# Will this change to a Trainium2 kernel pass its check?

The kernel runs 3 model parts in a row (qformer, siglip, santa) on the 8 cores of one Trainium2 chip. It is written with Tile and Bass and kept as a source tree under src/, which a build step joins into one file. The check builds it, runs it in the instruction-level simulator with the race detector on, and compares the outputs with a reference. The source before the change passes.

## The change

~~~diff
--- a/src/common/consts.py
+++ b/src/common/consts.py
@@ -1,17 +1,20 @@
+from concourse import mybir
 import ml_dtypes
 import numpy as np
 from src.common.arena import BF, F32
 class Consts:
     def __init__(self, k, put):
-        self.id32, self.ident = put("id32", [128, 128], F32), put("ident", [128, 128], BF)
-        self.ones = put("ones", [128, 128], BF)
+        self.ones, self.ident = put("ones", [128, 128], BF), put("ident", [128, 128], BF)
         self.epses = put("epses", [128, 2], F32)
-    def tables(self, nc):
+    def identity(self, k, s, ones):
+        s.pool.wait(ones)
+        how = dict(pattern=[[1, 128]], base=0, channel_multiplier=-1, compare_op=mybir.AluOpType.is_equal, fill=0.0)
+        s.pool.did(k.nc.gpsimd.affine_select(out=self.ident[:], in_=self.ones[:], **how))
+    def masks(self, nc):
         rows = np.zeros((8, 128), np.float32)
         rows[0::2, :64] = 1.0
         rows[1::2, 64:] = 1.0
-        half = nc.inline_tensor(rows.astype(ml_dtypes.bfloat16), name="half")
-        return nc.inline_tensor(np.eye(128, dtype=np.float32), name="eye"), half
+        return nc.inline_tensor(rows.astype(ml_dtypes.bfloat16), name="half")
     def fill(self, k, s):
         nc, pool = k.nc, s.pool
         for view, value in ((self.epses[:, 0:1], 1e-5), (self.epses[:, 1:2], 1e-6)):
--- a/src/common/setup.py
+++ b/src/common/setup.py
@@ -3,21 +3,15 @@
 from src.qformer import load as qformer_load
 def setup(k, p):
     nc, c, act, sp, take = k.nc, k.consts, k.nc.scalar, k.nc.sync, k.stream.take
-    eye, half = c.tables(nc)
+    half = c.masks(nc)
     with Section(k, "tokens") as s:
-        sem = take()
-        act.dma_start(out=c.id32[:], in_=eye[:, :]).then_inc(sem, 16)
-        s.counted(sem, 16, c.id32)
-        a = s.dve.did(nc.vector.memset(c.ones[:], 1.0))
-        b = s.dve.did(nc.vector.memset(k.warm.source[:], 1.0))
-        s.hand(c.ones, a)
-        s.hand(k.warm.source, b)
-        nc.vector.wait_ge(sem, 16)
-        s.dve.did(nc.vector.tensor_copy(c.ident[:], c.id32[:]))
-        for t, queue, (view, source) in zip(p.x_nat, (act, act, sp), qformer_load.tokens(k, p)):
+        for t, (view, source) in zip(p.x_nat, qformer_load.tokens(k, p)):
             sem = take()
-            queue.dma_start(out=view, in_=source).then_inc(sem, 16)
+            act.dma_start(out=view, in_=source).then_inc(sem, 16)
             s.counted(sem, 16, t)
+        ones = s.dve.did(nc.vector.memset(c.ones[:], 1.0))
+        s.dve.did(nc.vector.memset(k.warm.source[:], 1.0))
+        c.identity(k, s, ones)
     k.act_pid = act.partition_id()
     for t, view, source in qformer_load.value_weights(k, p):
         k.stream.load(t, (view, source), queue=act)
--- a/src/qformer/load.py
+++ b/src/qformer/load.py
@@ -33,7 +33,7 @@
     return [(p.w_v, p.w_v[:], blocks(k, "w_v")[:, :, own]), (p.row_v, p.row_v[:], k.ins["qformer_b_v"][own].unsqueeze(0))]
 def first(k, p, st):
     x = k.ins["qformer_x"]
-    src = k.ins["qformer_mem"].rearrange("(t p) f -> p t f", p=128)
+    src = k.ins["qformer_mem"].rearrange("(p t) f -> p t f", t=4)
     for t, cols in zip(p.mem_nat, (slice(0, 768), slice(768, 1408))):
         st.load(t, (t[:], src[:, :, cols]))
     st.load(p.x_own, (p.x_own[0:12, :], x[bass.ds(k.pid * 12, 12), :]), (p.x_own[12:32, :], x[bass.ds(k.pid * 20 + 96, 20), :]))
--- a/src/qformer/self_attention.py
+++ b/src/qformer/self_attention.py
@@ -31,10 +31,11 @@
     return keys, units, values, made
 def run(k, s, p, work, beside):
     keys, units, values, made = work
+    values(0)
     units = [(p.qz[:, u, :], p.kT_self[:], [keys, *units[u]]) for u in range(3)]
     groups = heads.whole(lambda t: p.v_self[:, t, :])
     nothing = lambda s: None
-    fill = [nothing, lambda s: values(0), lambda s: values(1), nothing, beside]
+    fill = [nothing, lambda s: values(1), nothing, nothing, beside]
     a = attend(k, s, units, 2, (groups, made), SCALE, SELF, k.attn.views(3, 2), heads.finish(k, s, p), fill)
     s.hand(p.mix_give, a)
 
--- a/src/schedule.py
+++ b/src/schedule.py
@@ -66,30 +66,30 @@
         k.x = Exchanges(k, names, [*p.shared(), *s.shared(), *t.shared(), k.y0_all, k.y1_all])
         setup(k, p)
         qformer_load.first(k, p, st)
+        qformer_load.later_vectors(k, k.stack3)
+        more_vectors(k, "vectors3", k.nc.sync, k.stack3)
+        extra = [*siglip_load.vectors(k, k.stack4), *santa_load.vectors(k, t, k.stack4)]
+        more_vectors(k, "vectors4", k.nc.sync, k.stack4, extra)
         qformer.self_half(k, p)
         st.after(p.mix_got[0])
         qformer_load.cross(k, p, st)
-        qformer_load.later_vectors(k, k.stack3)
-        more_vectors(k, "vectors3", k.nc.sync, k.stack3)
         qformer.first_out(k, p)
         qformer.cross_queries(k, p)
         st.after(p.x[0].all[-1])
         qformer_load.late(k, p, st)
         qformer_load.ffn_weights(k, p, st)
+        santa_load.loads(k, t, st, ("w_k",))
+        siglip_load.out_rest(k, st)
         qformer.cross_half(k, p)
-        extra = [*siglip_load.vectors(k, k.stack4), *santa_load.vectors(k, t, k.stack4)]
-        more_vectors(k, "vectors4", k.nc.sync, k.stack4, extra)
-        siglip_load.out_rest(k, st)
-        santa_load.loads(k, t, st, ("w_k",))
         qformer.second_out(k, p)
         st.after(p.x[1].all[-1])
         siglip_load.loads(k, s, st)
-        siglip_load.up_rest(k, s, st)
         qformer.ffn(k, p)
         pack(k, s)
         st.after(p.y.got[1])
         siglip_load.out_weights(k, s, st, slice(0, 4))
         siglip_load.down_rest(k, s, st)
+        siglip_load.up_rest(k, s, st)
         between(k, p, s)
         st.after(s.x[0].all[1])
         siglip_load.out_weights(k, s, st, slice(4, 8))
@@ -98,12 +98,12 @@
         natural(k, "y0_rows", p.y0T, p.y0, 6, (3,))
         st.after(s.mix_got)
         siglip_load.down_weights(k, s, st)
-        santa_load.loads(k, t, st, ("w_v",))
         siglip.out(k, s)
         st.after(s.x[1].all[1])
         santa_load.cache(k, "k_past", t.k_nat, st)
         for i in range(2):
             santa_load.half(k, st, "w_q", t.w_q, i)
+        santa_load.loads(k, t, st, ("w_v",))
         send(k, "y0", k.y0_all, p.y0, behind=s.x[1].all[1])
         siglip.ffn(k, s)
         santa.turn_keys(k, t)
~~~

## Review

Nothing has been printed yet beyond the change itself. The change touches constants, setup, the memory load layout, self attention order and the schedule. How does src/schedule.py order the loads, tiles and sections before the change?

~~~text
$ cat -n src/schedule.py | sed -n '1,80p'
1	from src.common.arena import BF, Arena
2	from src.common.attend import Scratch
3	from src.common.consts import Consts
4	from src.common.exchange import SP, Exchanges
5	from src.common.lines import Section
6	from src.common.norm import Norm
7	from src.common.rows_out import natural, send, store
8	from src.common.setup import more_vectors, setup
9	from src.common.stream import Stream
10	from src.common.warm import Warm
11	from src.common.vectors import Columns, Stack
12	from src.qformer import layer as qformer
13	from src.qformer import load as qformer_load
14	from src.qformer.plan import Plan as QformerPlan
15	from src.santa import layer as santa
16	from src.santa import load as santa_load
17	from src.santa import residual as santa_residual
18	from src.santa.plan import Plan as SantaPlan
19	from src.siglip import layer as siglip
20	from src.siglip import load as siglip_load
21	from src.siglip import residual as siglip_residual
22	from src.siglip.pack import pack
23	from src.siglip.plan import Plan as SiglipPlan
24	class Memory:
25	    def __init__(self, a):
26	        self.kept = a.region("kept", 25 * 1024)
27	        self.early = a.region("early", 43520)
28	        self.outs = a.region("outs", 24576)
29	        self.siglip = a.region("siglip", 29120)
30	        self.siglip_out = a.region("siglip_out", 20736)
31	        self.work = a.region("work", 62 * 1024)
32	        self.last = self.work.again(36 * 1024)
33	class State:
34	    def __init__(self, tc, ins, outs):
35	        self.tc, self.nc, self.ins, self.outs = tc, tc.nc, ins, outs
36	        self.arena = Arena(self.nc)
37	        self.memory = m = Memory(self.arena)
38	        put = m.kept.put
39	        self.sems = {n: tc.alloc_semaphore("line_" + n) for n in ("pe", "act", "dve", "pool")}
40	        self.consts, self.norm, self.attn = Consts(self, put), Norm(put), Scratch(put)
41	        self.stack, self.stack2, self.stack3, self.stack4 = (Stack(put, f"stack{i}", n) for i, n in enumerate((3, 21, 47, 100)))
42	        columns = Columns(self.stack, self.stack2, self.stack3, self.stack4)
43	        self.col, self.wide, self.cols, self.col16 = columns.col, columns.wide, columns.cols, columns.col16
44	        self.stream, self.warm = Stream(self), Warm(put, BF)
45	        self.y0_all = self.nc.dram_tensor("y0_all", [256, 768], BF)
46	        self.y1_all = self.nc.dram_tensor("y1_all", [256, 1152], BF)
47	        self.v_rows = self.nc.dram_tensor("v_rows", [12, 128], BF)
48	        self.w_rest = self.nc.dram_tensor("w_rest", [128, 1152], BF)
49	def between(k, p, s):
50	    with Section(k, "q_end") as sec:
51	        a = qformer.close(k, sec, p)
52	        siglip_residual.enter(k, sec, s, p.y0T, a)
53	    s.x[0].send(k)
54	def last(k, s, t):
55	    with Section(k, "s_end") as sec:
56	        santa_residual.enter(k, sec, t, s.y1T, siglip.close(k, sec, s))
57	    t.h.send(k)
58	    k.x.scatter("t_res", t.res_got[:], t.res_give[:].rearrange("p (s f) -> p s f", s=8))
59	def run(tc, ins, outs):
60	    k = State(tc, ins, outs)
61	    m, st = k.memory, k.stream
62	    p, s, t = QformerPlan(m), SiglipPlan(m), SantaPlan(m)
63	    with tc.manual_schedule():
64	        halves = [*p.x, p.y, *s.x, s.y, t.h]
65	        names = ["k", "v", "mix0", "mix1", "y0", "s_mix", "y1", "t_res", "t_q", "t_mix", "t_y", *[n for h in halves for n in h.names()]]
66	        k.x = Exchanges(k, names, [*p.shared(), *s.shared(), *t.shared(), k.y0_all, k.y1_all])
67	        setup(k, p)
68	        qformer_load.first(k, p, st)
69	        qformer.self_half(k, p)
70	        st.after(p.mix_got[0])
71	        qformer_load.cross(k, p, st)
72	        qformer_load.later_vectors(k, k.stack3)
73	        more_vectors(k, "vectors3", k.nc.sync, k.stack3)
74	        qformer.first_out(k, p)
75	        qformer.cross_queries(k, p)
76	        st.after(p.x[0].all[-1])
77	        qformer_load.late(k, p, st)
78	        qformer_load.ffn_weights(k, p, st)
79	        qformer.cross_half(k, p)
80	        extra = [*siglip_load.vectors(k, k.stack4), *santa_load.vectors(k, t, k.stack4)]
~~~

The schedule lines show that sections come from src/common/lines.py. The removed hand calls in setup depend on it. What do Section, hand, counted, did and wait emit in src/common/lines.py?

~~~text
$ cat -n src/common/lines.py | sed -n '1,80p'
1	import re
2	class Line:
3	    def __init__(self, engine, sem):
4	        self.engine, self.sem, self.n = engine, sem, 0
5	    def did(self, ins):
6	        ins.then_inc(self.sem, 1)
7	        self.n += 1
8	        return self, self.n
9	    def wait(self, *marks):
10	        for line, n in marks:
11	            self.engine.wait_ge(line.sem, n)
12	    def touch(self, *places):
13	        for place in places:
14	            first = [slice(0, 1)] * (len(place.shape) - 1) + [slice(0, 2)]
15	            self.did(self.engine.memzero(place[tuple(first)]))
16	        self.settle()
17	    def settle(self):
18	        if self.n:
19	            self.engine.wait_ge(self.sem, self.n)
20	class Section:
21	    def __init__(self, k, name):
22	        self.k, self.name, self.done, self.handed = k, name, {}, set()
23	        nc = k.nc
24	        engines = {"pe": nc.tensor, "act": nc.scalar, "dve": nc.vector, "pool": nc.gpsimd}
25	        self.pe, self.act, self.dve, self.pool = (Line(e, k.sems[n]) for n, e in engines.items())
26	        self.lines = self.pe, self.act, self.dve, self.pool
27	    def hand(self, tensor, *marks):
28	        tensor = self.k.arena.psum[tensor] if isinstance(tensor, int) else tensor
29	        for line, n in marks:
30	            self.done.setdefault((line.sem, n), []).append(tensor[:])
31	        self.handed.add(tensor.name)
32	    def counted(self, sem, total, *tensors):
33	        self.done[(sem, total)] = [t[:] for t in tensors]
34	        self.handed.update(t.name for t in tensors)
35	    def __enter__(self):
36	        self.guard = self.k.tc.tile_critical(name=self.name, done=self.done)
37	        self.guard.__enter__()
38	        return self
39	    def __exit__(self, kind, value, trace):
40	        if kind is None:
41	            tensors = self.k.arena.tensors
42	            for line in self.lines:
43	                if not line.n:
44	                    continue
45	                body = " ".join(str(i) for i in self.k.nc.cur_bb.bb.instructions if str(i.engine) == str(line.engine.engine))
46	                named = dict.fromkeys(re.findall(r"sym_ap\(([^)]*)\)", body))
47	                rest = [tensors[n][:] for n in named if n in tensors and n not in self.handed]
48	                self.done.setdefault((line.sem, line.n), []).extend(rest)
49	        return self.guard.__exit__(kind, value, trace)
~~~

Lines.py showed that unhanded tensors that an engine's instructions name join that engine's last mark. Self attention is changed by running values(0) before attend. What engines, PSUM banks and marks do values and the following units use in src/qformer/self_attention.py?

~~~text
$ cat -n src/qformer/self_attention.py | sed -n '1,60p'
1	from concourse import mybir
2	from src.common.attend import attend
3	from src.common.matmul import chain
4	from src.qformer import heads
5	from src.qformer.config import SCALE
6	from src.qformer.plan import SELF
7	ALU = mybir.AluOpType
8	ACT = mybir.ActivationFunctionType
9	def project(k, s, p):
10	    nc, a, pe, act, ones = k.nc, k.arena, s.pe, s.act, k.consts.ones
11	    kps, qps = a.bank(3)[:, 0:256], a.bank(4)[:, 0:256]
12	    vps = a.bank(6)[:, 0:256].rearrange("p (t c) -> p t c", c=128)
13	    m = pe.did(chain(nc, kps, [(p.w_k[:, j, :], p.xT[:, j, :]) for j in range(6)]))
14	    n = pe.did(chain(nc, qps, [(p.w_q[:, j, :], p.xT[:, j, :]) for j in range(6)]))
15	    turned = k.stack.turn(k, s, 6)
16	    s.hand(6, turned)
17	    for line in (act, s.dve, s.pool):
18	        line.wait(turned)
19	    act.wait(m)
20	    keys = act.did(nc.scalar.activation(p.kT_self[:], kps, ACT.Identity, bias=k.col("q_b_k")))
21	    act.wait(heads.mask_bias(k, s, p, k.col("q_b_q"), 0))
22	    m = n
23	    units = heads.queries(k, s, p, qps, m, lambda lo, hi: k.col("q_b_q", parts=hi - lo, start=lo), 0)
24	    made = []
25	    def values(t):
26	        chain(nc, vps[:, t, :], [(p.xT[:, j, 128 * t : 128 * t + 128], p.w_v[:, j, :]) for j in range(6)], stop=False)
27	        m = pe.did(nc.tensor.matmul(vps[:, t, :], lhsT=ones[0:1, :], rhs=p.row_v[:], start=False, stop=True))
28	        if t:
29	            act.wait(m)
30	            made.append(act.did(nc.scalar.copy(p.v_self[:], vps)))
31	    return keys, units, values, made
32	def run(k, s, p, work, beside):
33	    keys, units, values, made = work
34	    units = [(p.qz[:, u, :], p.kT_self[:], [keys, *units[u]]) for u in range(3)]
35	    groups = heads.whole(lambda t: p.v_self[:, t, :])
36	    nothing = lambda s: None
37	    fill = [nothing, lambda s: values(0), lambda s: values(1), nothing, beside]
38	    a = attend(k, s, units, 2, (groups, made), SCALE, SELF, k.attn.views(3, 2), heads.finish(k, s, p), fill)
39	    s.hand(p.mix_give, a)
~~~

Line 12 and line 15 of self_attention.py put both vps and stack.turn on bank 6, and line 17 makes ACT, DVE and POOL but not PE wait for turned. Hazard: values(0) overwrites bank 6 early. Which engine reads bank 6 in turn, in src/common/vectors.py?

~~~text
$ cat -n src/common/vectors.py | sed -n '1,70p'
1	from src.common.arena import BF, F32
2	class Stack:
3	    def __init__(self, put, name, rows, dtype=BF):
4	        self.rows, self.used, self.at, self.parts = rows, 0, {}, []
5	        self.raw = put(name + "_raw", [rows, 128], dtype)
6	        self.cols, self.cols16 = put(name + "_cols", [128, rows], F32), put(name + "_cols16", [128, rows], BF)
7	    def add(self, name, src, rows, width=128, start=0, spread=None):
8	        if name not in self.at:
9	            n = 4 if spread else rows
10	            self.at[name] = (self.used, n)
11	            self.used += n
12	        first, step = spread or (0, 1)
13	        r0 = self.at[name][0] + first
14	        assert self.used <= self.rows, name
15	        out = self.raw[r0 : r0 + step * (rows - 1) + 1 : step, start : start + width]
16	        self.parts.append((out, src.rearrange("(r w) -> r w", w=width)))
17	    def reserve(self, name, n):
18	        self.at[name] = (self.used, n)
19	        self.used += n
20	        assert self.used <= self.rows, name
21	        return self.raw[self.used - n : self.used, :]
22	    def turn(self, k, s, bank):
23	        ps = k.arena.bank(bank, BF)[:, 0 : self.rows]
24	        a = s.pe.did(k.nc.tensor.transpose(ps, self.raw[:], k.consts.ident[0 : self.rows, 0 : self.rows]))
25	        s.dve.wait(a)
26	        s.dve.did(k.nc.vector.tensor_copy(self.cols16[:], ps))
27	        return s.dve.did(k.nc.vector.tensor_copy(self.cols[:], ps))
28	class Columns:
29	    def __init__(self, *stacks):
30	        self.stacks = stacks
31	    def find(self, name):
32	        return next((st.cols, *st.at[name]) for st in self.stacks if name in st.at)
33	    def cols(self, name, at, n):
34	        cols, c, _ = self.find(name)
35	        return cols[:, c + at : c + at + n]
36	    def col16(self, name, i):
37	        return next(st.cols16[:, st.at[name][0] + i : st.at[name][0] + i + 1] for st in self.stacks if name in st.at)
38	    def col(self, name, i=0, parts=128, start=0):
39	        cols, c, _ = self.find(name)
40	        return cols[start : start + parts, c + i : c + i + 1]
41	    def wide(self, name, width, lo=0, hi=None):
42	        cols, c, rows = self.find(name)
43	        hi = rows if hi is None else hi
44	        return cols[:, c + lo : c + hi].unsqueeze(2).broadcast_to([128, hi - lo, width])
~~~

Vectors.py lines 24 to 27 showed that DVE copies bank 6 out twice after the PE transpose, so bank 6 stays in use until the second copy. The remaining guard would be a PE wait in heads. Do mask_bias or queries in src/qformer/heads.py put a wait on PE?

~~~text
$ cat -n src/qformer/heads.py | sed -n '1,80p'
1	from concourse import mybir
2	ALU = mybir.AluOpType
3	ACT = mybir.ActivationFunctionType
4	def queries(k, s, p, ps, ready, bias, which):
5	    nc, act, dve, m = k.nc, s.act, s.dve, k.col("mask")
6	    low, up = slice(0, 64), slice(64, 128)
7	    dve.wait(ready)
8	    a = dve.did(nc.vector.tensor_scalar(p.qz[low, 0, :], ps[low, 0:128], bias(0, 64), None, ALU.add))
9	    act.wait(ready)
10	    b = act.did(nc.scalar.activation(p.qz[up, 1, :], ps[up, 128:256], ACT.Identity, bias=bias(64, 128)))
11	    c = dve.did(nc.vector.tensor_scalar(p.qz[low, 2, :], ps[low, 128:256], bias(0, 64), m[low, :], ALU.add, ALU.mult))
12	    masked = p.masked_bias[up, which : which + 1]
13	    d = act.did(nc.scalar.activation(p.qz[up, 2, :], ps[up, 0:128], ACT.Identity, bias=masked, scale=m[up, :]))
14	    return [a], [b], [c, d]
15	def zeros(k, s, p):
16	    for rows, u in ((slice(64, 128), 0), (slice(0, 64), 1)):
17	        s.pool.settle()
18	        s.pool.did(k.nc.gpsimd.memset(p.qz[rows, u, :], 0.0))
19	def mask_bias(k, s, p, bias, which):
20	    s.pool.settle()
21	    return s.pool.did(k.nc.gpsimd.tensor_tensor(p.masked_bias[:, which : which + 1], bias, k.col("mask"), ALU.mult))
22	def whole(value):
23	    return lambda u: [(slice(0, 128), slice(0, 128), value)]
24	def finish(k, s, p):
25	    nc, dve, m = k.nc, s.dve, k.col("mask")
26	    g = p.mix_give[:].rearrange("p s t -> p (s t)")
27	    def run(u, o, r, marks):
28	        dve.wait(*marks)
29	        if u < 2:
30	            rows = slice(64 * u, 64 * u + 64)
31	            return dve.did(nc.vector.tensor_tensor(g[rows, 128 * u : 128 * u + 128], o[rows, 0:128], r[rows, :], ALU.mult))
32	        for rows, cols in ((slice(0, 64), slice(128, 256)), (slice(64, 128), slice(0, 128))):
33	            a = dve.did(nc.vector.scalar_tensor_tensor(g[rows, cols], o[rows, 0:128], m[rows, :], r[rows, :], ALU.mult, ALU.mult))
34	        return a
35	    return run
~~~

Heads.py lines 4 to 21 put waits on DVE, ACT and POOL and none on PE, so they do not close the bank 6 hazard. Does something in src/qformer/layer.py stand on PE between project and run?

~~~text
$ cat -n src/qformer/layer.py | sed -n '1,75p'
1	from concourse import mybir
2	from src.common.ffn import down, up
3	from src.common.lines import Section
4	from src.common.out_proj import project
5	from src.common.warm import warm
6	from src.qformer import cross_attention, inputs, memory, residual, self_attention
7	from src.qformer.config import FF_BLOCKS
8	ALU = mybir.AluOpType
9	def self_half(k, p):
10	    with Section(k, "q_in") as s:
11	        warm(k, 5)
12	        inputs.turn_x(k, s, p)
13	    with Section(k, "q_self") as s:
14	        work = self_attention.project(k, s, p)
15	        self_attention.run(k, s, p, work, lambda s: memory.turn(k, s, p, range(0, 1)))
16	    k.x.scatter("mix0", p.mix_got[0][:], p.mix_give[:])
17	def first_out(k, p):
18	    with Section(k, "q_keys") as s:
19	        turned = memory.turn(k, s, p, range(1, 6))
20	        inputs.turn_own(k, s, p, 3, k.stack2.turn(k, s, 4))
21	        memory.keys(k, s, p, 0, 6, turned)
22	        s.pe.wait(*turned.values())
23	    with Section(k, "q_out0") as s:
24	        ps, a = project(k, s, lambda c: p.w_o[:, c, :], lambda c: p.mix_got[0][:, c, :], 8, 6, 0)
25	        marks = []
26	        fill = [lambda s: memory.keys(k, s, p, 6, 9), lambda s: memory.keys(k, s, p, 9, 12)]
27	        fill += [lambda s: marks.append(memory.keys(k, s, p, 12, 22)), lambda s: memory.keys_out(k, s, p, 1, marks[0])]
28	        residual.close(k, s, p, ps, (a,), ("q_g_a", "q_b_a", None), fill)
29	        memory.keys_out(k, s, p, 0, marks[0])
30	    p.x[0].send(k)
31	    k.x.within_pair("k", p.kT, p.k_give)
32	def cross_queries(k, p):
33	    with Section(k, "q_cross_q") as s:
34	        memory.values(k, s, p, (0,))
35	        cross_attention.query_bias(k, s, p)
36	        memory.values(k, s, p, (1,))
37	        for give in p.v_give:
38	            s.hand(give, (s.act, s.act.n), (s.dve, s.dve.n))
39	        cross_attention.queries(k, s, p)
40	        k.stack3.turn(k, s, 0)
41	        warm(k, 6)
42	    k.x.within_pair("v", p.v, p.v_give)
43	def cross_half(k, p):
44	    with Section(k, "q_cross") as s:
45	        s.act.touch(k.attn.pT, k.attn.recip)
46	        s.dve.touch(k.attn.diag, k.attn.maxes, p.mix_give)
47	        cross_attention.run(k, s, p)
48	        warm(k, 7)
49	    k.x.scatter("mix1", p.mix_got[1][:], p.mix_give[:])
50	def second_out(k, p):
51	    with Section(k, "q_out1") as s:
52	        s.dve.wait(p.b_co.make(k, s, lambda c, j: p.w_co[:, c, 128 * j : 128 * j + 128], 8, "q_b_cv", [(0, 6, 128, "q_b_co", 0)], 3))
53	        s.dve.did(k.nc.vector.tensor_tensor(p.xb[:], p.xb[:], p.b_co.wide(6, 32), ALU.add))
54	        s.dve.settle()
55	        ps, a = project(k, s, lambda c: p.w_co[:, c, :], lambda c: p.mix_got[1][:, c, :], 8, 6, 0)
56	        residual.close(k, s, p, ps, (a,), ("q_g_c", "q_b_c", "q_b_down"), [lambda s: warm(k, 2), lambda s: warm(k, 3)])
57	        p.b_up.make(k, s, lambda j, m: p.w_up[:, j, 128 * m : 128 * m + 128], 6, "q_b_c", [(0, 3, 128, "q_b_up", 0)], 4)
58	        warm(k, 18)
59	        k.nc.scalar.preload_act_table_set("gelu_apprx_tanh_and_others")
60	    p.x[1].send(k)
61	def ffn(k, p):
62	    with Section(k, "q_ffn") as s:
63	        marks = up(k, s, p.w_up, p.x[1], FF_BLOCKS, p.b_up.col, p.hid, (0, 1, 2))
64	        k.stack4.turn(k, s, 5)
65	        down(k, s, p.w_down, p.hid, marks, p.y, 0, FF_BLOCKS, (3, 4))
66	    p.y.send(k, 0)
67	    with Section(k, "q_down") as s:
68	        down(k, s, p.w_down, p.hid, [], p.y, 1, FF_BLOCKS, (6,))
69	        k.nc.scalar.preload_act_table_set("natural_log_exp_and_others")
70	        warm(k, 16)
71	    p.y.send(k, 1)
72	def close(k, s, p):
73	    s.dve.touch(k.norm.near, p.r, p.y0T)
74	    ps, a = p.y.fold(k, s, 0)
75	    fill = [lambda s: warm(k, 2), lambda s: warm(k, 3), lambda s: warm(k, 4)]
~~~

Layer.py lines 13 to 15 showed run following project in one section with nothing on PE between them. Which waits stood on PE inside attend before the fills ran, in src/common/attend.py?

~~~text
$ cat -n src/common/attend.py | sed -n '1,80p'
1	from concourse import mybir
2	from src.common.arena import BF, F32
3	from src.common.matmul import chain
4	from src.common.warm import BANK
5	ALU = mybir.AluOpType
6	ACT = mybir.ActivationFunctionType
7	class Rings:
8	    def __init__(self, rows, shifted, sums, outputs):
9	        self.rows, self.shifted, self.sums, self.outputs = rows, shifted, sums, outputs
10	    def banks(self):
11	        return [*self.rows, *self.shifted, *self.sums, *self.outputs]
12	def attend(k, s, units, tiles, values, scale, rings, scratch, finish, fill=()):
13	    nc, ones, ident = k.nc, k.consts.ones, k.consts.ident
14	    pe, act, dve = s.pe, s.act, s.dve
15	    diag, pT, maxes, recip = scratch
16	    pieces = -(-tiles // 4)
17	    each = tiles // pieces
18	    groups, value_marks = values
19	    fill, read, turned, exped, freed, summed = list(fill), [], [], [], [], []
20	    def maxima(u):
21	        q, keys, ready = units[u]
22	        pe.wait(*ready)
23	        for c in range(pieces):
24	            i = u * pieces + c
25	            if i >= len(rings.rows):
26	                pe.wait(read[i - len(rings.rows)])
27	            ps = k.arena.bank(rings.rows[i % len(rings.rows)])[:, 0 : 128 * each]
28	            a = pe.did(nc.tensor.matmul(ps, lhsT=q, rhs=keys[:, 128 * each * c : 128 * each * (c + 1)], start=True, stop=True))
29	            dve.wait(a)
30	            read.append(dve.did(nc.vector.tensor_reduce(maxes[:, 2 * u + c : 2 * u + c + 1], ps, mybir.AxisListType.X, ALU.max)))
31	        top, a = maxes[:, 2 * u : 2 * u + 1], read[-1]
32	        if pieces == 2:
33	            dve.wait(a)
34	            a = dve.did(nc.vector.tensor_tensor(top, top, maxes[:, 2 * u + 1 : 2 * u + 2], ALU.max))
35	        dve.wait(a)
36	        turned.append(dve.did(nc.vector.tensor_scalar(diag[:, u, :], ident[:], top, -1.0, ALU.mult, ALU.mult)))
37	    def weights(u):
38	        q, keys, _ = units[u]
39	        pe.wait(turned[u])
40	        for c in range(pieces):
41	            i = u * pieces + c
42	            if i >= len(rings.shifted):
43	                pe.wait(exped[i - len(rings.shifted)])
44	            ps = k.arena.bank(rings.shifted[i % len(rings.shifted)])[:, 0 : 128 * each]
45	            shift = diag[:, u, :].unsqueeze(1).broadcast_to([128, each, 128])
46	            nc.tensor.matmul(ps, lhsT=ones[:], rhs=shift, start=True, stop=False)
47	            for t in range(each):
48	                at = 128 * (each * c + t)
49	                ins = nc.tensor.matmul(ps[:, 128 * t : 128 * t + 128], lhsT=keys[:, at : at + 128], rhs=q, start=False, stop=t == each - 1)
50	            a = pe.did(ins)
51	            act.wait(a)
52	            exped.append(act.did(nc.scalar.activation(pT[:, u, each * c : each * (c + 1), :], ps, ACT.Exp, scale=scale)))
53	    def weigh(u):
54	        if u >= len(rings.sums):
55	            pe.wait(summed[u - len(rings.sums)])
56	        if u >= len(rings.outputs):
57	            pe.wait(freed[u - len(rings.outputs)])
58	        total = k.arena.bank(rings.sums[u % len(rings.sums)])[:, 0:128]
59	        for c in range(pieces):
60	            pe.wait(exped[u * pieces + c])
61	            pairs = [(ones[:], pT[:, u, t, :]) for t in range(each * c, each * (c + 1))]
62	            ins = chain(nc, total, pairs, start=c == 0, stop=c == pieces - 1)
63	        a = pe.did(ins)
64	        r = recip[:, 128 * (u % 4) : 128 * (u % 4) + 128]
65	        act.wait(a)
66	        a = act.did(nc.scalar.activation(r, total, ACT.Ln))
67	        summed.append(a)
68	        act.wait(a)
69	        inverse = act.did(nc.scalar.activation(r, r, ACT.Exp, scale=-1.0))
70	        pe.wait(*value_marks)
71	        o = k.arena.bank(rings.outputs[u % len(rings.outputs)])
72	        for rows, cols, value in groups(u):
73	            ins = chain(nc, o[rows, cols], [(value(t), pT[:, u, t, :]) for t in range(tiles)])
74	        a = pe.did(ins)
75	        freed.append(finish(u, o, r, (inverse, a)))
76	    n, lead = len(units), 1 if len(rings.rows) == 2 else 2
77	    for step in range(n + lead + 1):
78	        if step < n:
79	            maxima(step)
80	        if fill:
~~~

Attend.py line 22 made PE wait for keys before the fills, which came after ACT waited for turned; values(0) now stands ahead of that. Hazard next: mem rows are now permuted. The diff shows both mem_nat tiles filled from one source view, so both halves take the same new row order. Does src/qformer/memory.py use row positions anywhere?

~~~text
$ cat -n src/qformer/memory.py | sed -n '1,75p'
1	from concourse import mybir
2	from src.common.matmul import chain
3	from src.common.turn import turn_blocks
4	from src.qformer.plan import KEYS, TURN, VALUES
5	ALU = mybir.AluOpType
6	ACT = mybir.ActivationFunctionType
7	def turn(k, s, p, groups):
8	    freed = {}
9	    for g in groups:
10	        lo, hi = 2 * g, min(2 * g + 2, 11)
11	        nat, first = (p.mem_nat[0], 0) if hi <= 6 else (p.mem_nat[1], 6)
12	        if g - len(TURN) in freed:
13	            s.pe.wait(freed[g - len(TURN)])
14	        views = [nat[:, t, 128 * (j - first) : 128 * (j - first) + 128] for j in range(lo, hi) for t in range(4)]
15	        ps, ins = turn_blocks(k, views, TURN[g % len(TURN)], 128)
16	        a = s.pe.did(ins)
17	        line, copy = (s.act, k.nc.scalar.copy) if g in (1, 3) else (s.dve, k.nc.vector.tensor_copy)
18	        line.wait(a)
19	        freed[g] = line.did(copy(p.memT[:, lo:hi, :].rearrange("p j (t r) -> p (j t) r", r=128), ps))
20	        if g + len(TURN) not in groups:
21	            s.hand(TURN[g % len(TURN)], freed[g])
22	    return freed
23	def keys(k, s, p, lo, hi, turned={}):
24	    for i in range(lo, hi):
25	        j, h = divmod(i, 2)
26	        if i % 4 == 0 and i // 4 in turned:
27	            s.pe.wait(turned[i // 4])
28	        ins = k.nc.tensor.matmul(k.arena.bank(KEYS[h]), lhsT=p.w_ck[:, j, 64 * h : 64 * h + 128], rhs=p.memT[:, j, :], start=j == 0, stop=j == 10)
29	    return s.pe.did(ins)
30	def keys_out(k, s, p, h, ready):
31	    ps, bias, give = k.arena.bank(KEYS[h]), k.col(f"q_b_ck{h}"), p.k_give[h]
32	    line = (s.act, s.dve)[h]
33	    line.wait(ready)
34	    if h:
35	        a = line.did(k.nc.vector.tensor_scalar(give[:], ps, bias, None, ALU.add))
36	    else:
37	        a = line.did(k.nc.scalar.activation(give[:], ps, ACT.Identity, bias=bias))
38	    s.hand(KEYS[h], a)
39	    s.hand(give, a)
40	def values(k, s, p, banks):
41	    nc = k.nc
42	    for b in banks:
43	        bank = VALUES[b]
44	        ps = k.arena.bank(bank)[:, 0:384].rearrange("p (t c) -> p t c", c=192)
45	        for t in range(2):
46	            at = 128 * (2 * b + t)
47	            ins = chain(nc, ps[:, t, :], [(p.memT[:, j, at : at + 128], p.w_cv[:, j, :]) for j in range(11)])
48	        a = s.pe.did(ins)
49	        line, copy = (s.dve, nc.vector.tensor_copy) if b else (s.act, nc.scalar.copy)
50	        line.wait(a)
51	        for h in range(2):
52	            out = p.v_give[h][:, 256 * b : 256 * b + 256].rearrange("p (t c) -> p t c", c=128)
53	            a = line.did(copy(out, ps[:, :, 64 * h : 64 * h + 128]))
54	        s.hand(bank, a)
~~~

Memory.py builds keys and values from one memT, so permuted rows stay matched between the two. The bank 6 hazard lies inside one section, which lines.py line 36 opens as a tile_critical with done. What do the pages say of tile_critical sections?

~~~text
$ grep -rnE 'tile_critical|done=' docs
(library or docs, not printed)
~~~

The grep pointed to docs/trainium-docs/programming-models/02-tile.md, lines 118 to 160, where sections can share a semaphore and a body's instructions get no waits added between one another. How far does Tile order sections with done, and who waits at the entry, on those lines?

~~~text
$ cat -n docs/trainium-docs/programming-models/02-tile.md | sed -n '116,164p'
(library or docs, not printed)
~~~

The page says that with done= Tile makes a body instruction wait for earlier work from outside on its tensors and keeps counting a listed semaphore across sections until the context closes, and that it adds no waits from one instruction of a body to another, so bank 6 rests on explicit waits. Does chain in src/common/matmul.py put a wait on PE?

~~~text
$ cat -n src/common/matmul.py | sed -n '1,30p'
1	def chain(nc, out, pairs, start=True, stop=True):
2	    last = len(pairs) - 1
3	    for i, (lhsT, rhs) in enumerate(pairs):
4	        ins = nc.tensor.matmul(out, lhsT=lhsT, rhs=rhs, start=start and i == 0, stop=stop and i == last)
5	    return ins
~~~

Chain in matmul.py lines 1 to 5 adds no wait, and the page closed nothing inside the q_self body. Whether the detector reports bank 6 is still to be seen. What do the pages say of accesses to PSUM that nothing orders and of what counts as a race?

~~~text
$ grep -rnE 'race detector|detects? (a )?race|race detection|PSUM.*race|race.*PSUM' docs
(library or docs, not printed)
~~~

The PSUM page at line 206 says that unordered accesses of two engines to one bank and quadrant are reported. The bank 6 hazard rests on lines read in self_attention.py, vectors.py, heads.py, layer.py, attend.py and matmul.py. Does the check report PE and DVE on bank 6 without an order?

## Verdict

1. The change runs values(0) at the start of self_attention.run, ahead of attend; it was the second fill.
2. Line 12 of self_attention.py puts vps on bank 6, and line 15 turns k.stack through bank 6. In vectors.py lines 24 to 27, PE transposes, then DVE copies the bank out twice.
3. Before, attend.py line 22 made PE wait for keys, an ACT instruction issued after ACT waited for turned (self_attention.py lines 17 to 20). That ordered values(0) after both copies.
4. Now nothing does: line 17 leaves PE out, heads.py lines 4 to 21 wait on DVE, ACT and POOL, layer.py lines 13 to 15 add nothing, and chain has no wait. Project and run share section q_self, where Tile adds no waits between the body's own instructions. PE overwrites bank 6 while DVE reads it. This fires.
5. Memory rows: memT feeds keys and values alike (memory.py lines 23 to 47), so the new order matches.
6. The bank 6 race weighs most.

Forecast: data race.

## The check

~~~text
tile_stack_qformer_siglip_santa.py: 45 modules, 1585 lines
E   concourse.bass_interp.WorkerRaceCondition: Worker process crashed during simulation: 1 (exit code 1), 2 (exit code 1), 3 (exit code 1), 4 (exit code 1), 5 (exit code 1), 6 (exit code 1), 7 (exit code 1), 8 (exit code 1)
E   Worker 1 raised bass_rust.PsumBankConflict: PSUM bank conflict (core 0): DVE READ(bank6) and the earlier PE WRITE(bank6) both use PSUM bank 6, partitions 0-31, and nothing orders them: the earlier instruction is PE instruction #39 and engine DVE is only synchronized with PE instructions through #36. Two engines may not access one 2048-byte PSUM bank within the same 32-partition quadrant at the same time, reads included and whether or not their bytes overlap (here partitions 0-127 on PE and 0-127 on DVE): the bank is one single-ported RAM per partition and the hardware does not arbitrate. On trn2 the NEFF runs to completion and NRT reports TRAINIUM_NC_ERROR_TYPE_PSUM_COLLISION (NRT_EXEC_COMPLETED_WITH_ERR, code 1004), a colliding read can return corrupted data and a colliding Activation or DVE write is mostly dropped; measured for every pairing of a PE write, an Activation read or write and a DVE read or write in one block, clean across quadrants and across banks. Order the two with a semaphore wait, or put them on different banks. (neuron-cc's scheduler fences such pairs, in a pa
E   Prior Instruction I-410 :  PE Matmult out=[dt.float32@bank6_set:[[512, 128], [1, 128]]] in=[dt.bfloat16@timed_kernel/w_v_121_set+256:[[768, 128], [1, 128]], dt.bfloat16@timed_kernel/xT_138_set+512:[[1536, 128], [1, 128]]] start_tensor_calc=False stop_tensor_calc=False tile_size=(128, 128) tile_position=(0, 0)  layer=timed_kernel
E   Current Instruction I-393 : DVE TensorCopy wait:S[line_dve]>=5 out=[dt.bfloat16@timed_kernel/stack0_cols16_108_set:[[3, 128], [1, 3]]] in=[dt.bfloat16@bank6_set:[[1024, 128], [1, 3]]]  update:S[line_dve]++1 layer=timed_kernel
E   Prior WRITE AP: PhysicalAccessPattern(ap=[[512, 128], [1, 128]], offset=0, dtype=dt.float32, dynamic_ap_info=None, memref='bank6', memsetref='bank6_set', shape_register=None, bass_ap=None)
E   Current READ AP: PhysicalAccessPattern(ap=[[1024, 128], [1, 3]], offset=0, dtype=dt.bfloat16, dynamic_ap_info=None, memref='bank6', memsetref='bank6_set', shape_register=None, bass_ap=None)
E   Prior Instruction Traceback:
E     File "test_sim_stack_qformer_siglip_santa.py", line 1161, in test_tile_stack_qformer_siglip_santa
E       _rtest()
E     File "test_sim_stack_qformer_siglip_santa.py", line 867, in test_tile_stack_qformer_siglip_santa
E       _ret = tile_stack_qformer_siglip_santa_kernel(tc, ins, outs)
E     File "src/main.py:14, in tile_stack_qformer_siglip_santa_kernel
E       schedule__run(tc, ins, outs)
E     File "src/schedule.py:73, in schedule__run
E       qformer_layer__self_half(k, p)
E     File "src/qformer/layer.py:15, in qformer_layer__self_half
E       qformer_self_attention__run(k, s, p, work, lambda s: qformer_memory__turn(k, s, p, range(0, 1)))
E     File "src/qformer/self_attention.py:34, in qformer_self_attention__run
E       values(0)
E     File "src/qformer/self_attention.py:26, in values
E       common_matmul__chain(nc, vps[:, t, :], [(p.xT[:, j, 128 * t : 128 * t + 128], p.w_v[:, j, :]) for j in range(6)], stop=False)
E     File "src/common/matmul.py:4, in common_matmul__chain
E       ins = nc.tensor.matmul(out, lhsT=lhsT, rhs=rhs, start=start and i == 0, stop=stop and i == last)
E   Current Instruction Traceback:
E     File "test_sim_stack_qformer_siglip_santa.py", line 1161, in test_tile_stack_qformer_siglip_santa
E       _rtest()
E     File "test_sim_stack_qformer_siglip_santa.py", line 867, in test_tile_stack_qformer_siglip_santa
E       _ret = tile_stack_qformer_siglip_santa_kernel(tc, ins, outs)
E     File "src/main.py:14, in tile_stack_qformer_siglip_santa_kernel
E       schedule__run(tc, ins, outs)
E     File "src/schedule.py:73, in schedule__run
E       qformer_layer__self_half(k, p)
E     File "src/qformer/layer.py:14, in qformer_layer__self_half
E       work = qformer_self_attention__project(k, s, p)
E     File "src/qformer/self_attention.py:15, in qformer_self_attention__project
E       turned = k.stack.turn(k, s, 6)
E     File "src/common/vectors.py:26, in turn
E       s.dve.did(k.nc.vector.tensor_copy(self.cols16[:], ps))
E   (The other workers' errors are in this exception's `raised`, and on stderr.)
1 failed
~~~

## Finding the cause

The output answered yes: DVE's read of bank 6 in stack.turn and PE's write from values(0) have no order, with DVE synchronized to PE only through #36. Does a PE wait for turned, the mark of the second copy, cure it and let the rest of the change pass?

The message is PsumBankConflict on bank 6: DVE's TensorCopy into stack0_cols16, from vectors.py line 26, and the earlier PE Matmult from self_attention.py line 26 have no order. Line 15 sends the transpose of k.stack through bank 6, and DVE copies the bank out twice. Line 17 makes ACT, DVE and POOL wait for turned, the mark of the second copy, but leaves PE out. PE had that order through the wait for keys in attend.py line 22, because ACT makes keys after turned. The added line values(0), line 34 in the changed file, stands before attend, so PE goes from the transpose straight to the value matmuls in bank 6 while DVE's copies are still to come. The rest of the change plays no part in this message.

~~~diff
--- a/src/qformer/self_attention.py
+++ b/src/qformer/self_attention.py
@@ -14,7 +14,7 @@
     n = pe.did(chain(nc, qps, [(p.w_q[:, j, :], p.xT[:, j, :]) for j in range(6)]))
     turned = k.stack.turn(k, s, 6)
     s.hand(6, turned)
-    for line in (act, s.dve, s.pool):
+    for line in (pe, act, s.dve, s.pool):
         line.wait(turned)
     act.wait(m)
     keys = act.did(nc.scalar.activation(p.kT_self[:], kps, ACT.Identity, bias=k.col("q_b_k")))
~~~

PE now waits for the second DVE copy before values(0), so the conflict on bank 6 goes, while values(0) still runs ahead of attend. The check likely passes; the points still open are is_equal in affine_select, which the run got past at the build, and the exchange orders.

~~~text
tile_stack_qformer_siglip_santa.py: 45 modules, 1585 lines
Relative error of output 0 in the simulator: 3.470e-03
Relative error of output 1 in the simulator: 4.524e-03
Relative error of output 2 in the simulator: 5.280e-03
1 passed
~~~

## Why

In self_attention.py, project calls Stack.turn, which sends the transpose of k.stack through bank 6, and DVE copies the bank out twice; values writes the same bank. The change runs values(0) before attend, so PE no longer waits first for keys, which ACT makes after its wait for turned. The loop that waits for turned left PE out. The changed kernel's run raised PsumBankConflict, naming PE's Matmult from values(0) and DVE's TensorCopy into stack0_cols16. With only pe added to that loop, the check passed, which isolates the missing order.

In q_self, the matmuls of values(0) on bank 6 failed when PE was not ordered behind DVE's copies, and held when it was, through keys in the original source or by PE's wait for turned in the version that passed.

Read before the verdict: src/schedule.py:1-80, src/common/lines.py:1-80, src/qformer/self_attention.py:1-60, src/common/vectors.py:1-70, src/qformer/heads.py:1-80, src/qformer/layer.py:1-75, src/common/attend.py:1-80, src/qformer/memory.py:1-75, docs/trainium-docs/programming-models/02-tile.md:116-164, src/common/matmul.py:1-30.
